# Will this change to a Trainium2 kernel pass its check?

The kernel runs 3 model parts in a row (bitnet, griffin, tinyllama) on the 8 cores of one Trainium2 chip. It is written with Tile and Bass and kept as a source tree under src/, which a build step joins into one file. The check builds it, runs it in the instruction-level simulator with the race detector on, and compares the outputs with a reference. The source before the change passes.

## The change

~~~diff
--- a/src/bitnet/plan.py
+++ b/src/bitnet/plan.py
@@ -69,7 +69,7 @@
     *[(f"b_y{i}", [P, WIDTH[i]], BF, 5, 8) for i in THREE],
     ("b_y_mine", [P, 3, 256], BF, 6, 8),
     ("b_y_half", [P, 2, P], BF, 6, 8),
-    ("b_y_all", [P, 3, 8, 256], BF, 6, 13),
-    ("b_y_shared", [P, 2, 8, P], BF, 6, 13),
+    ("b_y_all", [P, 8, 3, 256], BF, 6, 13),
+    ("b_y_shared", [P, 8, 2, P], BF, 6, 13),
 ]
 
--- a/src/bitnet/result.py
+++ b/src/bitnet/result.py
@@ -1,6 +1,5 @@
 from src.bitnet.config import HALF_TOKENS, TOKENS, TWO
 from src.common.base import P
-from src.common.exchange import GATHER, GATHER_TOKENS
 from src.common.transpose import evacuate, transpose
 def turn_output(k, y):
     mine, half = k.tile("b_y_mine"), k.tile("b_y_half")
@@ -18,17 +17,17 @@
     return mine, half
 def tiles(k):
     return k.tile("b_y_all"), k.tile("b_y_shared")
-def send(ex, outs, mine, half, t):
-    ex.gather(outs[0][:, t], mine[:, t], GATHER)
-    if t == 2:
-        ex.gather(outs[1][:], half[:], GATHER_TOKENS)
-def store(k, every, shared):
-    out, issue = k.outs[0], k.nc.sync.dma_start
-    for t, (t0, n) in enumerate(TOKENS):
-        issue(out=out[t0 : t0 + n, 0:2048], in_=every[:n, t, :, :].rearrange("p r c -> p (r c)"))
+def send(k, ex, outs, mine):
+    for out, source in zip(outs, mine):
+        k.nc.gpsimd.tensor_copy(out[:, 0], source[:])
+        ex.to_first(out[:], [(lambda r, out=out: out[:, r], source[:])])
+def stores(k, every, shared):
+    out = k.outs[0]
+    main = out[:, 0:2048].rearrange("t (r c) -> t r c", r=8)
+    pairs = [(main[t0 : t0 + n], every[:n, :, t, :]) for t, (t0, n) in enumerate(TOKENS)]
     halves = out.rearrange("(b t) c -> b t c", b=2)[:, :, 2048:2560].rearrange("b t (a c) -> b t a c", a=4)
     for t, (t0, n) in enumerate(HALF_TOKENS):
-        source = shared[:n, t, :, :].rearrange("p (a b) c -> p b a c", b=2)
-        for b in range(2):
-            issue(out=halves[b, t0 : t0 + n], in_=source[:, b])
+        source = shared[:n, :, t, :].rearrange("p (a b) c -> p b a c", b=2)
+        pairs += [(halves[b, t0 : t0 + n], source[:, b]) for b in range(2)]
+    return pairs
 
--- a/src/common/exchange.py
+++ b/src/common/exchange.py
@@ -1,18 +1,41 @@
 from contextlib import contextmanager
-from src.common.base import GROUP
+from concourse.replica_groups import get_cc_xor_peer_info
+from concourse import mybir
+from src.common.base import GROUP, RANKS
 GATHER = "R p c -> S p R c"
 GATHER_TOKENS = "R p t c -> S p t R c"
 GATHER_ROWS = "R p c -> S (R p) c"
 class Exchange:
-    def __init__(self, cc):
-        self.cc, self.used = cc, 0
+    def __init__(self, k, cc):
+        self.k, self.cc, self.used = k, cc, 0
+    def _next(self):
+        self.used += 1
+        return self.cc.sems[self.used - 1]
     def gather(self, dst, src, pattern=GATHER, **sizes):
-        sem = self.cc.sems[self.used]
-        self.used += 1
+        sem = self._next()
         inc = self.cc.remote_dma_broadcast_einops(dst, src, remote_sem=sem, repeat=pattern, sizes=sizes or None)
         self.cc.wait_inc(sem, inc, acquire=[dst])
+    def to_first(self, whole, pairs):
+        sem, pool = self._next(), [mybir.EngineType.Pool]
+        for arm in self.k.tc.SwitchCoreId(pool):
+            rank = arm.logical % RANKS
+            if rank:
+                to = get_cc_xor_peer_info(arm.logical, rank, node_id_4=arm.node_id_4)
+                for slot, source in pairs:
+                    self.cc.remote_dma(
+                        slot(rank),
+                        source,
+                        remote_sem=sem,
+                        pid=to.peer_pid,
+                        routing_id=to.peer_routing_id,
+                        dma_engine_mask=to.peer_dma_mask,
+                    )
+            else:
+                peers = (get_cc_xor_peer_info(arm.logical + r, r, node_id_4=arm.node_id_4) for r in range(1, RANKS))
+                engines = sum(bin(peer.peer_dma_mask).count("1") for peer in peers)
+                self.cc.wait_inc(sem, engines * len(pairs), acquire=[whole])
 @contextmanager
-def exchange(k, outs, gathers=None, stream=None):
-    with k.tc.collective(replica_groups=GROUP, shared_outs=[o[:] for o in outs], sems=gathers or len(outs), stream=stream) as cc:
-        yield Exchange(cc)
+def exchange(k, outs, gathers=None):
+    with k.tc.collective(replica_groups=GROUP, shared_outs=[o[:] for o in outs], sems=gathers or len(outs)) as cc:
+        yield Exchange(k, cc)
 
--- /dev/null
+++ b/src/common/outputs.py
@@ -0,0 +1,8 @@
+from concourse import mybir
+from src.common.base import RANKS
+def store_on_first(k, pairs):
+    for arm in k.tc.SwitchCoreId([mybir.EngineType.SP]):
+        if arm.logical % RANKS == 0:
+            for out, source in pairs:
+                k.nc.sync.dma_start(out=out, in_=source)
+
--- a/src/griffin/plan.py
+++ b/src/griffin/plan.py
@@ -43,6 +43,6 @@
     *[(f"g_hid{i}", [P, 8, T], BF, 9, 10) for i in FOUR],
     ("g_y", [P, 2, T], BF, 10, 12),
     ("g_y_mine", [P, 2, OWN], BF, 11, 12),
-    ("g_y_all", [P, 2, 8, OWN], BF, 11, 13),
+    ("g_y_all", [P, 8, 2, OWN], BF, 11, 13),
 ]
 
--- a/src/griffin/result.py
+++ b/src/griffin/result.py
@@ -1,5 +1,4 @@
 from src.common.base import P
-from src.common.exchange import GATHER_TOKENS
 from src.common.transpose import evacuate, transpose
 from src.griffin.config import OWN, TOKENS
 def turn_output(k, y):
@@ -11,8 +10,9 @@
         evacuate(k, mine[:n, t, :].rearrange("t (p i) -> t i p", i=2), ps[:n, 0:OWN].rearrange("t (i p) -> t i p", i=2))
     return mine
 def send(k, ex, out, mine):
-    ex.gather(out[:], mine[:], GATHER_TOKENS)
-def store(k, every):
-    for t, (t0, n) in enumerate(TOKENS):
-        k.nc.sync.dma_start(out=k.outs[1][t0 : t0 + n, :], in_=every[:n, t, :, :].rearrange("p r c -> p (r c)"))
+    k.nc.gpsimd.tensor_copy(out[:, 0], mine[:])
+    ex.to_first(out[:], [(lambda r: out[:, r], mine[:])])
+def stores(k, every):
+    out = k.outs[1].rearrange("t (r c) -> t r c", r=8)
+    return [(out[t0 : t0 + n], every[:n, :, t, :]) for t, (t0, n) in enumerate(TOKENS)]
 
--- a/src/schedule.py
+++ b/src/schedule.py
@@ -9,6 +9,7 @@
 from src.common.handover import HandOver
 from src.common.kernel import Kernel, Rank
 from src.common.norms import Rstd
+from src.common.outputs import store_on_first
 from src.common.stream import Stream, landed_plan
 from src.common.vectors import row_of
 from src.griffin import branches, gates
@@ -117,22 +118,19 @@
     w = k.stream
     x, out0 = [y0[i][:, 0:256] for i in range(2)], result.tiles(k)
     gathered = [k.tile(f"g_u{i}") for i in range(2)]
-    with exchange(k, [*gathered, out0[0]]) as ex:
+    with exchange(k, [*gathered, *out0]) as ex:
         rstd = Rstd(k, "g_n1", handover.rows, GRIFFIN_D)
         own_u, side = branches.branches(k, ex, gathered, handover.chunks, rstd, w["g_wu"], w["g_wy"])
-        mine0 = result.turn_output(k, y0)
-        result.send(ex, out0, *mine0, 0)
+        result.send(k, ex, out0, result.turn_output(k, y0))
     w.window(6, gathered[1][:, 0, :])
     k.blocks = cache.query_blocks(k)
     gates.load_table(k, 0, AF.Exp)
     z = [k.tile(f"g_z{i}") for i in range(2)]
-    with exchange(k, [*z, out0[0]]) as ex:
+    with exchange(k, z) as ex:
         gates.recurrence(k, ex, z, gathered, w["g_wr"], w["g_wi"], own_u, side, k.prepared)
-        result.send(ex, out0, *mine0, 1)
     handover = HandOver(k, ("g_x1_mine", "g_sq1_", "g_x1g", "g_row1", "g_rows1"), 2)
-    with exchange(k, [*handover.outs, *out0], 5) as ex:
+    with exchange(k, handover.outs) as ex:
         x1 = gffn.output_projection(k, ex, handover, z, w["g_wo"], x)
-        result.send(ex, out0, *mine0, 2)
     w.window(7, handover.rows)
     hidden = [k.tile(f"g_hid{i}") for i in range(4)]
     with exchange(k, hidden) as ex:
@@ -151,14 +149,13 @@
     x = two.own_input(k, y1)
     out1 = gresult.turn_output(k, y1)
     half = tqkv.take_half(k, gathered)
-    result.store(k, *out0)
     with exchange(k, [mixed, every]) as ex:
         gresult.send(k, ex, every, out1)
         ps = tqkv.project(k, half, w["t_wq"], w["t_wk"], w["t_wv"])
         qk, v = tqkv.scale_rows(k, *ps, tqkv.rstd(k, half))
         roped = tqkv.rotate(k, qk, k.tiny_tables)
         tattend.attend(k, ex, mixed, roped, v, k.blocks, kT, w)
-    gresult.store(k, every)
+    store_on_first(k, [*result.stores(k, *out0), *gresult.stores(k, every)])
     two.output_projection(k, mixed, w["t_wo"], x)
 def run(tc, ins, outs):
     plan = [*consts.PLAN, *landed_plan(LANDED), *vectors.plan(15), *BITNET, *GRIFFIN, *TINYLLAMA]
~~~

## Review

The change replaces gathers of the output tiles with sends to rank 0 and a store under a core switch. What does src/schedule.py hold around the exchanges and the stores?

~~~text
$ cat -n src/schedule.py | sed -n '90,169p'
90	        attend.attend(k, ex, chunks, queries, keys, every, pair)
91	    xT = embed.turn_own_input(k, *own)
92	    k.vectors.turn(k)
93	    handover = HandOver(k, ("b_x1_mine", "b_sq", "b_x1g", "b_row", "b_rows"), 3)
94	    with exchange(k, handover.outs) as ex:
95	        x1 = wo.output_projection(k, ex, handover, chunks, w["b_wo"], xT)
96	    w.window(3, handover.rows)
97	    k.prepared = gates.prepare(k)
98	    rest = ffn.rest_weights(k, w["b_wg"], w["b_wu"])
99	    k.tiny_tables = tangles.spread(k, k.tiny_row)
100	    hidden = [k.tile(f"b_hid{i}") for i in range(4)]
101	    ffn.clear_rests(k, hidden)
102	    with exchange(k, hidden, 5) as ex:
103	        rstd = Rstd(k, "b_n2", handover.rows, BITNET_D, power=1)
104	        ffn.up(k, ex, hidden, handover.chunks, rstd, w["b_wg"], w["b_wu"], rest)
105	    w.window(4, hidden[2][:, 0, :])
106	    handover = HandOver(k, ("g_x_mine", "g_sq", "g_x", "g_row", "g_rows"), 2)
107	    with exchange(k, handover.outs) as ex:
108	        def done(i, y):
109	            if i < 2:
110	                handover.send(ex, i, y[i][:, 0:256], k.vectors("griffin_g_a", i), k.consts.ones[:])
111	            if i == 1:
112	                handover.send_squares(ex)
113	        y = ffn.down(k, hidden, w["b_wd"], x1, done)
114	    w.window(5, handover.rows)
115	    return y, handover
116	def griffin_layer(k, y0, handover):
117	    w = k.stream
118	    x, out0 = [y0[i][:, 0:256] for i in range(2)], result.tiles(k)
119	    gathered = [k.tile(f"g_u{i}") for i in range(2)]
120	    with exchange(k, [*gathered, out0[0]]) as ex:
121	        rstd = Rstd(k, "g_n1", handover.rows, GRIFFIN_D)
122	        own_u, side = branches.branches(k, ex, gathered, handover.chunks, rstd, w["g_wu"], w["g_wy"])
123	        mine0 = result.turn_output(k, y0)
124	        result.send(ex, out0, *mine0, 0)
125	    w.window(6, gathered[1][:, 0, :])
126	    k.blocks = cache.query_blocks(k)
127	    gates.load_table(k, 0, AF.Exp)
128	    z = [k.tile(f"g_z{i}") for i in range(2)]
129	    with exchange(k, [*z, out0[0]]) as ex:
130	        gates.recurrence(k, ex, z, gathered, w["g_wr"], w["g_wi"], own_u, side, k.prepared)
131	        result.send(ex, out0, *mine0, 1)
132	    handover = HandOver(k, ("g_x1_mine", "g_sq1_", "g_x1g", "g_row1", "g_rows1"), 2)
133	    with exchange(k, [*handover.outs, *out0], 5) as ex:
134	        x1 = gffn.output_projection(k, ex, handover, z, w["g_wo"], x)
135	        result.send(ex, out0, *mine0, 2)
136	    w.window(7, handover.rows)
137	    hidden = [k.tile(f"g_hid{i}") for i in range(4)]
138	    with exchange(k, hidden) as ex:
139	        rstd = Rstd(k, "g_n2", handover.rows, GRIFFIN_D)
140	        gffn.up(k, ex, hidden, handover.chunks, rstd, w["g_wg"], w["g_wup"])
141	    gathered = k.tile("t_x")
142	    with exchange(k, [gathered]) as ex:
143	        y = gffn.down(k, hidden, w["g_wd"], x1, lambda i, y: None)
144	        tqkv.send(k, ex, gathered, y)
145	    w.window(8, gathered[:, 0, 0, :])
146	    kT = cache.turn_keys(k, cache.arrange(k, w["t_kp_raw"], "t_kp"))
147	    return y, kT, gathered, out0
148	def tinyllama_layer(k, y1, gathered, kT, out0):
149	    w = k.stream
150	    mixed, every = k.tile("t_mix"), k.tile("g_y_all")
151	    x = two.own_input(k, y1)
152	    out1 = gresult.turn_output(k, y1)
153	    half = tqkv.take_half(k, gathered)
154	    result.store(k, *out0)
155	    with exchange(k, [mixed, every]) as ex:
156	        gresult.send(k, ex, every, out1)
157	        ps = tqkv.project(k, half, w["t_wq"], w["t_wk"], w["t_wv"])
158	        qk, v = tqkv.scale_rows(k, *ps, tqkv.rstd(k, half))
159	        roped = tqkv.rotate(k, qk, k.tiny_tables)
160	        tattend.attend(k, ex, mixed, roped, v, k.blocks, kT, w)
161	    gresult.store(k, every)
162	    two.output_projection(k, mixed, w["t_wo"], x)
163	def run(tc, ins, outs):
164	    plan = [*consts.PLAN, *landed_plan(LANDED), *vectors.plan(15), *BITNET, *GRIFFIN, *TINYLLAMA]
165	    with tc.sbuf_pool(name="sbuf", bufs=1) as sbuf, tc.psum_pool(name="psum", bufs=8) as psum:
166	        k = Kernel(tc, ins, outs, Arena(sbuf, psum, plan))
167	        with tc.manual_schedule():
168	            k.stream = Stream(k, [*weights.LOADS, *gweights.LOADS, *tweights.LOADS], WINDOWS)
169	            y0, handover = bitnet_layer(k)
~~~

Lines 120 to 161 show four exchanges that carried output pieces (opened at lines 120, 129, 133 and 155) and two stores on every core; they do not show the end of the kernel past line 169. Hazards to settle: semaphore counts at rank 0, the local Pool copy against remote writes, reuse of the tiles, and the peer arithmetic. Which files and lines of the library define the collective, its remote_dma, wait_inc, SwitchCoreId and the peer information?

~~~text
$ grep -rnE 'def (remote_dma|wait_inc|collective|SwitchCoreId|get_cc_xor_peer_info|remote_dma_broadcast)|class (SwitchCoreId|.*Collective|.*PeerInfo)|logical' lib/concourse
(library or docs, not printed)
~~~

In lib/ the search pointed to replica_groups.py lines 531 to 561 for the peer information. How does the function at line 551 set the mask, and is the count in the two directions alike?

~~~text
$ cat -n lib/concourse/replica_groups.py | sed -n '549,620p'
(library or docs, not printed)
~~~

Lines 560 to 565 pair the core with its xor peer and take the mask from self to peer; the change makes the same call with the same arguments (core base plus r, bit r) on the sender and in rank 0's sum, so both see one mask. Where in lib/ are remote_dma and wait_inc of the collective defined, and what does one send add to a semaphore?

~~~text
$ grep -rnE 'remote_dma\b|wait_inc|remote_sem|SwitchCoreId|shared_outs' lib/concourse/tile.py
(library or docs, not printed)
~~~

The search pointed to lib/concourse/tile.py: the rules of the collective at lines 600 to 700 and wait_inc at 727. What rules govern sends inside SwitchCoreId arms and buffers that receive them?

~~~text
$ cat -n lib/concourse/tile.py | sed -n '592,671p'
(library or docs, not printed)
~~~

How is a marker inside an arm treated when other arms do not wait?

~~~text
$ cat -n lib/concourse/tile.py | sed -n '751,830p'
(library or docs, not printed)
~~~

Lines 756 to 759 and 643 to 650 show that arms may announce different totals, that the join pads the other arms to the largest, and that the increment of a point-to-point send on a local_sem= slot is one for each engine in the union of its masks. Now the Pool copies of whole tiles are a further hazard, since they read every row. Which rows does the output turning write in b_y_mine and b_y_half?

~~~text
$ cat -n src/bitnet/result.py | sed -n '1,34p'
1	from src.bitnet.config import HALF_TOKENS, TOKENS, TWO
2	from src.common.base import P
3	from src.common.exchange import GATHER, GATHER_TOKENS
4	from src.common.transpose import evacuate, transpose
5	def turn_output(k, y):
6	    mine, half = k.tile("b_y_mine"), k.tile("b_y_half")
7	    k.nc.gpsimd.memset(mine[64:128, 2, :], 0.0)
8	    k.nc.gpsimd.memset(half[:, 1, :], 0.0)
9	    for t, (t0, n) in enumerate(TOKENS):
10	        ps = k.arena.half("y")
11	        for i in range(2):
12	            transpose(k, ps[:n, i * P : (i + 1) * P], y[i][:, t0 : t0 + n])
13	        evacuate(k, mine[:n, t, :].rearrange("t (p i) -> t i p", i=2), ps[:n, 0:TWO].rearrange("t (i p) -> t i p", i=2))
14	    for t, (t0, n) in enumerate(HALF_TOKENS):
15	        ps = k.arena.half("y")
16	        transpose(k, ps[:n, 0:P], y[2][:, t0 : t0 + n])
17	        evacuate(k, half[:n, t, :], ps[:n, 0:P])
18	    return mine, half
19	def tiles(k):
20	    return k.tile("b_y_all"), k.tile("b_y_shared")
21	def send(ex, outs, mine, half, t):
22	    ex.gather(outs[0][:, t], mine[:, t], GATHER)
23	    if t == 2:
24	        ex.gather(outs[1][:], half[:], GATHER_TOKENS)
25	def store(k, every, shared):
26	    out, issue = k.outs[0], k.nc.sync.dma_start
27	    for t, (t0, n) in enumerate(TOKENS):
28	        issue(out=out[t0 : t0 + n, 0:2048], in_=every[:n, t, :, :].rearrange("p r c -> p (r c)"))
29	    halves = out.rearrange("(b t) c -> b t c", b=2)[:, :, 2048:2560].rearrange("b t (a c) -> b t a c", a=4)
30	    for t, (t0, n) in enumerate(HALF_TOKENS):
31	        source = shared[:n, t, :, :].rearrange("p (a b) c -> p b a c", b=2)
32	        for b in range(2):
33	            issue(out=halves[b, t0 : t0 + n], in_=source[:, b])
~~~

Bitnet's mine is zeroed in rows 64 to 128 of tile 2 and half in all rows of tile 1. The core switch makes another hazard: cores other than the first write no output 0 and 1. Where does the library compare outputs of several cores?

~~~text
$ grep -rnE 'allclose|output_shard|out_shard|replicated|unwritten|uninit|per.core outputs|worker' lib/concourse/bass_utils.py
(library or docs, not printed)
~~~

Where does the library define the core switch in tile.py?

~~~text
$ grep -rnE 'SwitchCoreId|remote_dma\(|def remote_dma|_from_here|_entry_barrier_wait_once' lib/concourse/tile.py
(library or docs, not printed)
~~~

The plan keeps b_y_all, b_y_shared and g_y_all through phase 13, and their byte sizes keep the same factors; the searches pointed to lib/concourse/tile.py line 2623 and bass_utils.py line 1395. What does the core switch do at its join and to engines that it names?

~~~text
$ cat -n lib/concourse/tile.py | sed -n '2623,2702p'
(library or docs, not printed)
~~~

What happens to outputs that a core leaves unwritten?

~~~text
$ cat -n lib/concourse/bass_utils.py | sed -n '1390,1425p'
(library or docs, not printed)
~~~

How does the barrier wait get attached inside arms of a switch?

~~~text
$ cat -n lib/concourse/tile.py | sed -n '1416,1470p'
(library or docs, not printed)
~~~

The engines named in the call are dispatched into the arms, Pool in to_first and SP in store_on_first, and the other engines bypass them (lines 2643 to 2645). Accesses to the pool tiles of this context stay ordered across arms, except those through their dram_disjoint_views (lines 2651 to 2652). An output that is given no starting contents starts as 0xFF bytes. Which cores' outputs are read stays open. The lines read support matching peers, slots, lifetimes and layouts; the count of arrivals is likely.

## Verdict

1. The change sends outputs 0 and 1 to the first core instead of broadcasting them, adds a Pool copy into slot 0 and stores under a core switch, traced just before the TinyLlama output projection.
2. Count: sender and receiver call get_cc_xor_peer_info with the same core and bit, so the masks agree; tile.py 645 to 646 gives one increment per engine for a local slot, likely the same for arrivals. Each send set has its own slot: 2 + 2 in the first Griffin exchange. Lines 756 to 759 let arms differ and pad the join.
3. Entry: the collective's first operation in a basic block takes the wait for the entry barrier, and later ones in that block take none (1416 to 1429).
4. Memory: the permuted tiles keep their byte sizes and live through phase 13, so the later store reads live tiles.
5. Unwritten rows: BitNet memsets rows 64 to 128 of tile 2 and the second half tile.
6. Layout: old [t, r] and new [r, t] indices select the same columns in the stores.
7. The copy into slot 0, then a marker over the whole tile, then the store: lines 2651 to 2652 say that Tile orders accesses to this context's pool tiles across arms, except through their dram_disjoint_views; that the store keeps its wait on the copy is likely, not read.
8. The weightiest risk, still open: the other seven cores never write outputs 0 and 1, which likely stay 0xFF bytes there (bass_utils.py 1395 to 1400), which would be NaN if they are compared. No line read shows which cores are compared; the first core alone is judged likelier, so the kernel likely passes.

Forecast: passes.

## The check

~~~text
tile_stack_bitnet_griffin_tinyllama.py: 41 modules, 1583 lines
Relative error of output 0 in the simulator: 5.557e-03
Relative error of output 1 in the simulator: 7.025e-03
Relative error of output 2 in the simulator: 7.030e-03
1 passed
~~~

## What the pass rests on

The check passed, with relative errors of 5.557e-03, 7.025e-03 and 7.030e-03 for outputs 0, 1 and 2; a pass does not show which cores it compared. What happens if the first core's wait names the source tile of the send in place of the tile that the peers write?

In Exchange.to_first of src/common/exchange.py, wait_inc names whole in acquire on the first core. That makes the stores to outputs 0 and 1 on the sync queue wait for the slots that the seven peers write. With the source tile named instead, the count stays the same, but the stores of g_y_all should follow only the local Pool copy into slot 0, with no later exchange opened between the send and the store. The peers' slots would then be read before or while they land.

~~~diff
--- a/src/common/exchange.py
+++ b/src/common/exchange.py
@@ -33,7 +33,7 @@
             else:
                 peers = (get_cc_xor_peer_info(arm.logical + r, r, node_id_4=arm.node_id_4) for r in range(1, RANKS))
                 engines = sum(bin(peer.peer_dma_mask).count("1") for peer in peers)
-                self.cc.wait_inc(sem, engines * len(pairs), acquire=[whole])
+                self.cc.wait_inc(sem, engines * len(pairs), acquire=[pairs[0][1]])
 @contextmanager
 def exchange(k, outs, gathers=None):
     with k.tc.collective(replica_groups=GROUP, shared_outs=[o[:] for o in outs], sems=gathers or len(outs)) as cc:
~~~

The build should succeed and the run should fail on worker 1, likely as a bad read: a store on the sync queue reads slots of g_y_all that are uninitialized; a RaceCondition on the same tile is the next likeliest.

~~~text
tile_stack_bitnet_griffin_tinyllama.py: 41 modules, 1583 lines
E   concourse.bass_interp.WorkerFailure: Worker process crashed during simulation: 1 (exit code 1)
E   Worker 1 raised RuntimeError: Attempt to read data for sbuf tensor g_y_all_3197 (id: 312) accessed memory that's potentially conflicting with
E     - t_kp_raw_0_2786 (debug: Some(OpDebugInfo(OpDebugInfoData { op_name: None, tensorizer_id: None, filename: Some("tile_stack_bitnet_griffin_tinyllama.py"), lineno: Some(263), bass_funcname: Some("common_arena__Arena.tile"), kernel_name: Some("test_tile_stack_bitnet_griffin_tinyllama:timed_kernel"), 
E     - t_kp_raw_1_2791 (debug: Some(OpDebugInfo(OpDebugInfoData { op_name: None, tensorizer_id: None, filename: Some("tile_stack_bitnet_griffin_tinyllama.py"), lineno: Some(263), bass_funcname: Some("common_arena__Arena.tile"), kernel_name: Some("test_tile_stack_bitnet_griffin_tinyllama:timed_kernel"), 
E    [len(self.mem_ids) = 336]
E   caused by RuntimeError: in instruction I-4003: OpDebugInfo(OpDebugInfoData { op_name: None, tensorizer_id: None, filename: Some("tile_stack_bitnet_griffin_tinyllama.py"), lineno: Some(366), bass_funcname: Some("common_outputs__store_on_first"), kernel_name: Some("test_tile_stack_bitnet_griffin_tinyllama:timed_kernel"), 
1 failed
~~~

## Why

In src/common/exchange.py, to_first has the first core's wait_inc name in acquire the tile that the peers write. By the docstring of wait_inc in lib/concourse/tile.py, where acquire names buffers written by the peers, what this core reads from or writes to them afterwards waits for the arrivals. That version passed. With only that argument changed to the source tile, worker 1 failed in store_on_first: its read of g_y_all met memory potentially conflicting with t_kp_raw_0 and t_kp_raw_1. The runs do not isolate b_y_all and b_y_shared, the Pool copy into slot 0, the count, or which cores' outputs are compared.

To carry away: the check passed where the wait for the peers' sends named the tile that they write; where it named the source tile instead, the store of g_y_all read bytes not last written through g_y_all.

Read before the verdict: src/schedule.py:90-169, lib/concourse/replica_groups.py:549-620, lib/concourse/tile.py:592-671, lib/concourse/tile.py:751-830, src/bitnet/result.py:1-34, lib/concourse/tile.py:2623-2702, lib/concourse/bass_utils.py:1390-1425, lib/concourse/tile.py:1416-1470.
